# Will this change to a Trainium2 kernel pass its check?

The kernel runs 3 model parts in a row (gptneo, difft, gpt2xl) on the 8 cores of one Trainium2 chip. It is written with Tile and Bass and kept as a source tree under src/, which a build step joins into one file. The check builds it, runs it in the instruction-level simulator with the race detector on, and compares the outputs with a reference. The source before the change passes.

## The change

~~~diff
--- a/src/difft/enter.py
+++ b/src/difft/enter.py
@@ -4,16 +4,17 @@
 from src.common.world import ACT, ALU, AX
 from src.difft.config import CHUNKS, CUT, EPS, HEAD_GAIN, KT, PIECES, WIDTH
 from src.difft.plan import P
-def constants(k):
+def load(k):
     nc, a, ins = k.nc, k.arena, k.ins
     consts.averager(k, "d_mean", WIDTH)
     for n in ("cos", "sin"):
         nc.gpsimd.dma_start(out=a.new(f"d_{n}")[:], in_=ins[P + n][:, :].rearrange("(j p) e -> p j e", p=128))
-    gh, ghb = a.new("d_gh"), a.new("d_ghb")
-    nc.gpsimd.dma_start(out=ghb[:], in_=ins[P + "g_h"][:].partition_broadcast(128))
-    nc.vector.tensor_scalar(out=gh[:], in0=ghb[:], scalar1=HEAD_GAIN, scalar2=None, op0=ALU.mult)
-    lam, x, c = a.new("d_lam"), a.new("d_lamx"), a.new("d_cut")
-    nc.gpsimd.dma_start(out=lam[:].rearrange("p a e -> p (a e)"), in_=ins[P + "lam"][:, :].flatten().partition_broadcast(128))
+    nc.gpsimd.dma_start(out=a.new("d_ghb")[:], in_=ins[P + "g_h"][:].partition_broadcast(128))
+    nc.gpsimd.dma_start(out=a.new("d_lam")[:].rearrange("p a e -> p (a e)"), in_=ins[P + "lam"][:, :].flatten().partition_broadcast(128))
+def constants(k):
+    nc, a = k.nc, k.arena
+    nc.vector.tensor_scalar(out=a.new("d_gh")[:], in0=a.get("d_ghb")[:], scalar1=HEAD_GAIN, scalar2=None, op0=ALU.mult)
+    lam, x, c = a.get("d_lam"), a.new("d_lamx"), a.new("d_cut")
     pairs = lam[:].rearrange("p (a b) e -> p a b e", b=2)
     nc.vector.tensor_tensor(out=x[:], in0=pairs[:, :, 0, :], in1=pairs[:, :, 1, :], op=ALU.mult)
     nc.vector.tensor_reduce(out=c[:, 0:2], in_=x[:], axis=AX.X, op=ALU.add)
--- a/src/difft/plan.py
+++ b/src/difft/plan.py
@@ -7,15 +7,15 @@
 def every(stage):
     return tuple(f"d{s}.{stage}" for s in CHUNKS)
 TILES = {
-    "d_mean": ([128, 128], F32, "d.const", every("mid")),
+    "d_mean": ([128, 128], F32, "d.load", every("mid")),
     "d_gh": ([128, DV], F32, "d.const", every("attn")),
-    "d_ghb": ([128, DV], BF16, "d.const", "d.const"),
-    "d_lam": ([128, 4, DQ], BF16, "d.const", "d.const"),
+    "d_ghb": ([128, DV], BF16, "d.load", "d.const"),
+    "d_lam": ([128, 4, DQ], BF16, "d.load", "d.const"),
     "d_lamx": ([128, 2, DQ], F32, "d.const", "d.const"),
     "d_cut": ([128, 4], F32, "d.const", every("attn")),
-    "d_cos": ([128, 4, 48], BF16, "d.const", every("qkv")),
-    "d_sin": ([128, 4, 48], BF16, "d.const", every("qkv")),
-    "d_h": ([128, KT, 128], BF16, "dA.qkv", every("qkv"), 2),
+    "d_cos": ([128, 4, 48], BF16, "d.load", every("qkv")),
+    "d_sin": ([128, 4, 48], BF16, "d.load", every("qkv")),
+    "d_h": ([128, KT, 128], BF16, "dA.qkv", every("qkv")),
     "d_rope": ([128, 2, 384], F32, "dA.qkv", every("qkv")),
     "d_qk": ([128, 2 * PAIR, DQ], BF16, "dA.qkv", every("qkv"), 2),
     "d_qT": ([DQ, PAIR, 512], BF16, "dA.qkv", every("attn")),
--- a/src/gptneo/config.py
+++ b/src/gptneo/config.py
@@ -7,6 +7,6 @@
 CHUNKS = {"A": A, "B": B}
 PARTS = {"A": A.part("gA", 0, 2), "B": B.part("gB", 2, 2), "C": B.part("gC", 4, 1)}
 PIECES = 2
-NORM_PIECES = 1
+NORM_PIECES = 2
 WHOLE = {"A": "gA", "B": "gB", "C": "gB"}
 
--- a/src/gptneo/mlp.py
+++ b/src/gptneo/mlp.py
@@ -3,17 +3,20 @@
 from src.common.spread import gathered
 from src.common.world import ACT, F32
 from src.gptneo.config import KT, MT, NORM_PIECES, PARTS, PIECES, WHOLE
+AHEAD = 2
 def up(k, chunk):
     nc, a, n = k.nc, k.arena, chunk.name
     hid, w, b = a.new(f"{n}_hid"), k.w["g_wup"], k.vec["gptneo_b_up"]
     x = gathered(k, n, KT, NORM_PIECES)
-    for m in range(MT):
-        out = a.bank("mm", [128, 8, chunk.own], F32)
+    for m0 in range(0, MT, AHEAD):
+        ms = range(m0, m0 + AHEAD)
+        outs = [a.bank("mm", [128, 8, chunk.own], F32) for _ in ms]
         for lo, hi in ((0, KT // 2), (KT // 2, KT)):
-            chain(nc, out, [(w(kt)[:, m * 128 : (m + 1) * 128], x(kt)) for kt in range(lo, hi)], lo == 0, hi == KT)
-            if hi == KT:
-                nc.scalar.activation(out=hid[:, m, :, :], in_=out, func=ACT.Gelu_apprx_tanh, bias=b[:, m : m + 1], scale=1.0)
-            yield
+            for m, out in zip(ms, outs):
+                chain(nc, out, [(w(kt)[:, m * 128 : (m + 1) * 128], x(kt)) for kt in range(lo, hi)], lo == 0, hi == KT)
+                if hi == KT:
+                    nc.scalar.activation(out=hid[:, m, :, :], in_=out, func=ACT.Gelu_apprx_tanh, bias=b[:, m : m + 1], scale=1.0)
+                yield
 def down(k, part):
     a = k.arena
     chunk, own = PARTS[part]
--- a/src/gptneo/norm.py
+++ b/src/gptneo/norm.py
@@ -18,7 +18,7 @@
 def standard(k, chunk):
     for j in chunk.range:
         xn = k.arena.new(f"g_xn{j}")
-        on = "a" if j == chunk.range[-1] else "v"
+        on = "v" if j == chunk.first else "a"
         standardize(k, k.arena.get(f"g_x{j}")[:], xn[:], 128, WIDTH, EPS, on, xn[:])
         yield
 def run(k, chunk):
--- a/src/order.py
+++ b/src/order.py
@@ -1,10 +1,11 @@
 START = """
 +g_x01 +g_gb +g_wq +g_wk +g_wv +g_x234 +g_xown
+d.load
 gA.stat gA.norm
-gA.qkv*2 gA.attn*1 gB.stat*1 gA.qkv*1 gA.attn*1 gA.qkv*1 gB.stat*1 gA.qkv*2 gB.stat
+gA.qkv*2 gA.attn*1 gB.stat*1 gA.qkv*1 gA.attn*1 gB.stat*1 gA.qkv*3 gA.attn*1 gB.stat
 +g_wo +g_wup
-vec.turn gA.attn*2 gB.norm*5 gA.attn*1 gB.norm*5 gA.attn gB.norm
-g.own
+vec.turn gA.attn*1 gB.norm*5 gA.attn*1 gB.norm*5 gA.attn gB.norm
+g.own d.const
 gA.wo
 """
 REST = """
@@ -12,23 +13,23 @@
 gB.qkv*2 gB.attn*1 gB.qkv*1 gA.mid*2 gB.attn*1 gB.qkv*1 gA.mid gB.qkv
 gB.attn*2 gA.up*2 gB.attn*1 gA.up*2 gB.attn*1 gA.up*2 gB.attn*1 gA.up*2 gB.attn
 +d_wqkv +d_wo +d_wgu
-gB.wo d.const
-gA.up*6 gB.mid*1 gA.up gB.mid*1 gA.down*1 gB.mid gA.down
+gB.wo
+gA.up*6 gB.mid*1 gA.up gB.mid*1 gA.down*1 gB.mid gA.down*1
++d_wdown
+gA.down
 gB.up*4 gA.fin*2 gB.up*2 gA.fin*1 gB.up*6 dA.qkv*1 gB.up*2 dA.qkv gB.up
-+d_wdown
-dA.attn*1 gB.down*1 gA.fin*1 dA.attn*1 gB.down*1
-+x_k
-gA.fin dA.attn*1 gB.down*1 dA.attn gB.down*1 dA.wo gB.down
++x_k +x_wqkv
+dA.attn*1 gB.down*1 gA.fin*1 dA.attn*1 gB.down*1 gA.fin dA.attn*1 gB.down*1 dA.attn gB.down*1 dA.wo gB.down
 gC.down*2 dA.mid*1 gC.down*1 dA.mid gC.down
-+x_wqkv
-gB.fin*2 x.cache*2 gB.fin*1 dA.up*2 gC.fin*2 dA.up gC.fin*1 dA.down
-x.cache*3 dB.qkv*2 dA.fin*1 dB.attn*1 dB.qkv dA.fin dB.attn*1 dC.qkv*1 dB.attn*1 dC.qkv gB.fin
-+x_wo x.bias
+gB.fin*2 x.cache*3 gB.fin*1 x.cache*4 dA.up*2 gC.fin*2 dA.up gC.fin*1 dA.down
++x_wo
+dB.qkv*2 dA.fin*1 dB.attn*1 dB.qkv dA.fin dB.attn*1 dC.qkv*1 dB.attn*1 dC.qkv gB.fin
+x.bias
 dC.attn*1 dB.attn*1 gC.fin x.qkv*1 dC.attn*1 dB.attn dC.attn*1
 +x_v
-dB.wo x.qkv dC.attn x.cache
+dB.wo x.qkv dC.attn
+dC.wo x.cache
 +x_wup
-dC.wo
 x.attn*2 dB.mid*1 x.attn*1 dB.mid x.attn*2 dC.mid*1 x.attn*1
 +x_wdown
 dC.mid x.attn
@@ -37,9 +38,8 @@
 dB.down
 x.up
 dC.down
-dB.fin
 x.down
-dC.fin
+dB.fin*1 dC.fin dB.fin
 x.fin
 """
 TEXTS = (START, REST)
--- a/src/stages.py
+++ b/src/stages.py
@@ -99,6 +99,8 @@
         head, what = name.split(".")
         if head == "vec":
             return once(lambda: (k.vec.turn(0), k.vec.turn(1)))
+        if name == "d.load":
+            return once(lambda: d_enter.load(k))
         if name == "d.const":
             return once(lambda: d_enter.constants(k))
         if head == "x":
~~~

## Review

The change moves loads into d.load, makes d_h single-buffered, splits the norm exchange in two pieces, pairs banks in gptneo up, and reorders stages. Which files make up src/?

~~~text
$ wc -l src/*
    1 src/NAME
  206 src/build.py
   86 src/common/arena.py
    1 src/common/bass_.py
   57 src/common/colnorm.py
   23 src/common/consts.py
   24 src/common/ctx.py
   19 src/common/exchange.py
   23 src/common/order.py
   31 src/common/partial.py
    9 src/common/pipeline.py
   28 src/common/rownorm.py
   19 src/common/rows.py
   17 src/common/rsqrt.py
   10 src/common/softmax.py
   23 src/common/spread.py
   75 src/common/stream.py
   14 src/common/total.py
   27 src/common/vectors.py
   35 src/common/world.py
   48 src/difft/attention.py
    8 src/difft/config.py
   30 src/difft/enter.py
   12 src/difft/finish.py
   23 src/difft/mlp.py
   54 src/difft/plan.py
   17 src/difft/proj.py
   41 src/difft/qkv.py
   76 src/gpt2xl/attention.py
   44 src/gpt2xl/cache.py
    8 src/gpt2xl/config.py
   40 src/gpt2xl/enter.py
   60 src/gpt2xl/mlp.py
   15 src/gpt2xl/norm.py
   57 src/gpt2xl/plan.py
   33 src/gptneo/attention.py
   11 src/gptneo/config.py
   14 src/gptneo/finish.py
   21 src/gptneo/mlp.py
   49 src/gptneo/norm.py
   51 src/gptneo/plan.py
   17 src/gptneo/proj.py
   17 src/gptneo/qkv.py
    8 src/main.py
   45 src/order.py
   45 src/schedule.py
  108 src/stages.py
 1680 total
~~~

The listing shows 47 files and 1680 lines, with src/common/arena.py at 86 lines as the likely allocator. How does the arena place tiles, when does it release them, and how does it hand out banks?

~~~text
$ cat -n src/common/arena.py | sed -n '1,80p'
1	import bisect
2	import math
3	import random
4	from concourse import mybir
5	from src.common.world import F32
6	ALIGN = 32
7	BANK = 2048
8	CAPACITY = 212_800
9	def size_of(shape, dtype, bufs):
10	    per = math.prod(shape[1:]) * mybir.dt.size(dtype)
11	    return (per + ALIGN - 1) // ALIGN * ALIGN * bufs
12	def place(rows, names):
13	    placed, out = [], {}
14	    for name in names:
15	        size, born, dies = rows[name]
16	        at = 0
17	        for off, end, b, d in placed:
18	            if b <= dies and born <= d:
19	                if off - at >= size:
20	                    break
21	                at = max(at, end)
22	        bisect.insort(placed, (at, at + size, born, dies))
23	        out[name] = at
24	    return out, max((p[1] for p in placed), default=0)
25	def pack(rows, limit=0, seeds=8, tries=1500):
26	    best = None
27	    for seed in range(1, seeds + 1):
28	        rng = random.Random(seed)
29	        names = sorted(rows, key=lambda n: ((rows[n][1] - rows[n][2]) * rng.uniform(0.7, 1.3), n))
30	        now = place(rows, names)
31	        for i in range(tries):
32	            best = now if best is None or now[1] < best[1] else best
33	            if best[1] <= limit:
34	                return best
35	            name = rng.choice([n for n in names if now[0][n] + rows[n][0] >= now[1] - BANK])
36	            at = names.index(name)
37	            trial = names[:at] + names[at + 1 :]
38	            trial.insert(rng.randrange(at + 1), name)
39	            then = place(rows, trial)
40	            if then[1] <= now[1] + 3000 * (1 - i / tries) * rng.random():
41	                names, now = trial, then
42	    return best
43	def spans(order):
44	    first, last = {"start": -1, "end": len(order)}, {"start": -1, "end": len(order)}
45	    for i, (stage, _) in enumerate(order):
46	        first.setdefault(stage, i)
47	        last[stage] = i
48	    return first, last
49	def rows_of(order, tables):
50	    first, last = spans(order)
51	    table, rows = {}, {}
52	    for part in tables:
53	        for name, (shape, dtype, born, dies, *rest) in part.items():
54	            assert name not in table, name
55	            bufs = rest[0] if rest else 1
56	            table[name] = (shape, dtype, bufs)
57	            end = max(last[d] for d in (dies if isinstance(dies, tuple) else (dies,)))
58	            rows[name] = (size_of(shape, dtype, bufs), first[born], end)
59	            assert first[born] <= end, name
60	    return table, rows
61	class Arena:
62	    def __init__(self, tc, order, tables, banks):
63	        self.tc, self.banks, self.last = tc, banks, {}
64	        self.table, rows = rows_of(order, tables)
65	        self.offsets, self.high = pack(rows, CAPACITY)
66	        assert self.high <= CAPACITY, f"arena: {self.high} bytes of {CAPACITY}"
67	    def open(self, stack):
68	        self.sb = stack.enter_context(self.tc.tile_pool(name="arena", bufs=1))
69	        self.ps = stack.enter_context(self.tc.psum_pool(name="banks", bufs=1))
70	    def new(self, name):
71	        shape, dtype, bufs = self.table[name]
72	        tile = self.sb.tile(list(shape), dtype, name=name, tag=name, bufs=bufs, offset=self.offsets[name])
73	        self.last[name] = tile
74	        return tile
75	    def get(self, name):
76	        return self.last[name] if name in self.last else self.new(name)
77	    def bank(self, group, shape, dtype):
78	        first, count, each = self.banks[group]
79	        flat = self.ps.tile([128, each * BANK // 4], F32, name=f"ps_{group}", tag=group, bufs=count, offset=first * BANK)
80	        if dtype != F32:
~~~

Placement is first-fit packing over stage-index lifetimes with a 212800 byte limit, and new takes a tile at that offset. The packing depends on stage positions. How does src/schedule.py build the order, the banks and the stream of weights?

~~~text
$ cat -n src/schedule.py | sed -n '1,45p'
1	from contextlib import ExitStack
2	from src import order, stages
3	from src.common import colnorm, consts, rownorm, rsqrt, vectors
4	from src.common.arena import Arena
5	from src.common.ctx import Ctx
6	from src.common.order import finished, parse, play
7	from src.common.stream import Stream
8	from src.common.vectors import Vectors
9	from src.common.world import ENGINES
10	from src.difft import enter as d_enter
11	from src.difft import plan as d_plan
12	from src.gpt2xl import enter as x_enter
13	from src.gpt2xl import plan as x_plan
14	from src.gptneo import plan as g_plan
15	BANKS = {"mm": (0, 3, 1), "at": (3, 3, 1), "tp": (6, 2, 1)}
16	ORDERED = ({ENGINES.PE, ENGINES.Activation, ENGINES.DVE, ENGINES.SP}, {ENGINES.PE})
17	def tables():
18	    return [consts.TILES, rownorm.TILES, colnorm.TILES, rsqrt.TILES, vectors.TILES, g_plan.TILES, d_plan.TILES, x_plan.TILES]
19	def constants(k):
20	    ins = k.ins
21	    consts.identity(k, "ident")
22	    consts.masks(k)
23	    k.vec = Vectors(k)
24	    named = lambda layer, names: {layer + n: ins[layer + n] for n in names}
25	    k.vec.load(0, named(g_plan.P, g_plan.VECTORS) | named(d_plan.P, d_plan.VECTORS))
26	    k.vec.load(1, named(x_plan.P, x_plan.VECTORS))
27	    consts.averager(k, "g_mean", 2048)
28	def run(tc, ins, outs):
29	    parts = [parse(t) for t in order.TEXTS]
30	    places = sum(parts, [])
31	    arena = Arena(tc, places, tables(), BANKS)
32	    k = Ctx(tc, ins, outs, arena)
33	    with ExitStack() as stack:
34	        arena.open(stack)
35	        stream = Stream(k)
36	        k.w = stream.weights
37	        for loads in (g_plan.loads, d_plan.loads, x_plan.loads):
38	            loads(stream, ins)
39	        with tc.nc.named_scope("start"):
40	            constants(k)
41	        live, stage = {}, stages.make(k, stream)
42	        for part, engines in zip(parts, ORDERED):
43	            with tc.manual_schedule(engines=engines):
44	                play(k, part, stage, live)
45	        finished(live)
~~~

BANKS gives mm three banks, START orders PE, Activation, DVE and SP by hand, REST orders PE alone. Tables of tiles from the three layers enter one placement. Which tiles does the gptneo plan list, with which lifetimes and buffers?

~~~text
$ cat -n src/gptneo/plan.py | sed -n '1,51p'
1	from src.common import partial, spread, stream as st
2	from src.common.world import BF16, F32, cut
3	from src.gptneo.config import CHUNKS, DH, HEADS, HIDDEN, KT, MT, NORM_PIECES, PARTS, PIECES, WIDTH
4	P = "gptneo_"
5	SPEC = {P + n: cut(2, 1) for n in ("w_q", "w_k", "w_v", "w_up")} | {P + n: cut(2, 0) for n in ("w_o", "w_down")} | {P + "b_up": cut(1, 0)}
6	VECTORS = ("b_o", "g_m", "b_m", "b_down", "b_up")
7	COLS = HEADS * DH
8	TILES = {
9	    "g_mean": ([128, 128], F32, "start", "gB.mid"),
10	    "g_xown": ([80, WIDTH], BF16, "+g_xown", "g.own"),
11	    "g_gb": ([128, 2, KT], BF16, "+g_gb", "+g_gb"),
12	    "g_gbf": ([128, 2, KT], F32, "+g_gb", "gB.norm"),
13	    "g_hT": ([128, KT, 640], BF16, "gA.norm", "gB.qkv"),
14	    "g_qT": ([128, HEADS, 640], BF16, "gA.qkv", "gB.attn"),
15	    "g_kT": ([128, HEADS, 640], BF16, "gA.qkv", "gB.attn"),
16	    "g_v": ([128, 5, COLS], BF16, "gA.qkv", "gB.attn"),
17	    "g_p": ([128, 384], BF16, "gA.attn", "gB.attn", 3),
18	    "g_pT": ([128, 384], BF16, "gA.attn", "gB.attn", 3),
19	    "g_stat": ([128, 3], F32, "gA.attn", "gB.attn", 4),
20	}
21	for n in ("g_wq", "g_wk", "g_wv"):
22	    TILES |= st.rows(n, [128, KT, COLS], BF16, "gB.qkv", 2)
23	TILES |= st.rows("g_wo", [128, HEADS, WIDTH], BF16, "gB.wo")
24	TILES |= st.rows("g_wup", [128, KT, HIDDEN], BF16, "gB.up", 4)
25	TILES |= st.rows("g_wdown", [128, MT, WIDTH], BF16, ("gB.down", "gC.down"), 4)
26	for j in range(5):
27	    s = "AB"[j >= 2]
28	    TILES[f"g_x{j}"] = ([128, WIDTH], BF16, "+g_x01" if j < 2 else "+g_x234", f"g{s}.stat")
29	    TILES[f"g_xn{j}"] = ([128, WIDTH], BF16, f"g{s}.stat", f"g{s}.norm")
30	for s, c in CHUNKS.items():
31	    n = c.name
32	    TILES |= {
33	        f"{n}_res": ([128, c.own, KT], F32, "g.own", "gA.fin" if s == "A" else ("gB.fin", "gC.fin")),
34	        f"{n}_mixT": ([128, HEADS, 8, c.blocks, 16], BF16, f"{n}.attn", f"{n}.wo"),
35	        f"{n}_x1": ([128, c.own, KT], F32, f"{n}.mid", f"{n}.mid"),
36	        f"{n}_hid": ([128, MT, 8, c.own], BF16, f"{n}.up", "gA.down" if s == "A" else ("gB.down", "gC.down")),
37	    }
38	    TILES |= partial.rows(f"{n}1", c, KT, PIECES, f"{n}.wo", f"{n}.mid")
39	    TILES |= spread.rows(n, c, KT, NORM_PIECES, f"{n}.mid", f"{n}.up")
40	for s, (c, _) in PARTS.items():
41	    n = c.name
42	    TILES |= {
43	        f"{n}_y": ([128, c.own, KT], BF16, f"{n}.fin", f"d{s}.mid"),
44	        f"{n}_rows": ([c.own, WIDTH], BF16, f"{n}.fin", f"{n}.fin"),
45	    }
46	    TILES |= partial.rows(f"{n}2", c, KT, PIECES, f"{n}.down", f"{n}.fin")
47	def loads(stream, ins):
48	    for n in ("w_q", "w_k", "w_v"):
49	        stream.add("g_" + n.replace("_", ""), ins[P + n], turned=True)
50	    for n in ("w_o", "w_up", "w_down"):
51	        stream.add("g_" + n.replace("_", ""), ins[P + n])
~~~

NORM_PIECES goes from 1 to 2 in src/gptneo/config.py and gathered reads it. How does src/common/spread.py use the number of pieces?

~~~text
$ cat -n src/common/spread.py | sed -n '1,23p'
1	from src.common.exchange import all_gather
2	from src.common.world import BF16
3	def rows(name, chunk, tiles, pieces, made, used):
4	    per = tiles // pieces
5	    out = {}
6	    for i in range(pieces):
7	        out[f"{name}_h{i}"] = ([128, per, chunk.own], BF16, made, used)
8	        out[f"{name}_all{i}"] = ([128, 8, per, chunk.own], BF16, made, used)
9	    return out
10	class Spread:
11	    def __init__(self, k, name, chunk, tiles, pieces):
12	        self.k, self.name, self.chunk, self.pieces, self.per = k, name, chunk, pieces, tiles // pieces
13	    def tiles(self, piece):
14	        return slice(piece * self.per, (piece + 1) * self.per)
15	    def new(self, piece):
16	        return self.k.arena.new(f"{self.name}_h{piece}")[:]
17	    def send(self, piece, h):
18	        every = self.k.arena.new(f"{self.name}_all{piece}")
19	        all_gather(self.k, every[:].rearrange("p r m t -> p r (m t)"), h.rearrange("p m t -> p (m t)"), (self.chunk.name, piece))
20	def gathered(k, name, tiles, pieces):
21	    every = [k.arena.get(f"{name}_all{i}") for i in range(pieces)]
22	    per = tiles // pieces
23	    return lambda kt: every[kt // per][:, :, kt % per, :]
~~~

Spread.send passes the pair of chunk name and piece as a key to all_gather, and two pieces now give two keys. How does src/difft/qkv.py use d_h, whose buffers fall from two to one, and what does it keep live across its yields?

~~~text
$ cat -n src/difft/qkv.py | sed -n '1,41p'
1	from src.common.ctx import chain
2	from src.common.pipeline import rounds
3	from src.common.world import ALU, BF16, F32
4	from src.difft.config import CHUNKS, DQ, DV, KT, PAIR, PIECES, SCALE
5	def rotate(k, qk, ps, j):
6	    nc, a = k.nc, k.arena
7	    r = a.new("d_rope")
8	    halves = ps.rearrange("p (s e) -> p s e", e=48)
9	    for i, table in enumerate(("d_cos", "d_sin")):
10	        t = a.get(table)[:, j, :].unsqueeze(1).to_broadcast([128, 8, 48])
11	        nc.vector.tensor_tensor(out=r[:, i, :].rearrange("p (s e) -> p s e", e=48), in0=halves, in1=t, op=ALU.mult)
12	    v = r[:].rearrange("p i (s h e) -> p i s h e", h=2, e=48)
13	    out = qk[:].rearrange("p s (h e) -> p s h e", h=2)
14	    nc.vector.tensor_tensor(out=out[:, :, 0, :], in0=v[:, 0, :, 0, :], in1=v[:, 1, :, 1, :], op=ALU.subtract)
15	    nc.vector.tensor_tensor(out=out[:, :, 1, :], in0=v[:, 0, :, 1, :], in1=v[:, 1, :, 0, :], op=ALU.add)
16	def run(k, letter):
17	    nc, a, chunk = k.nc, k.arena, CHUNKS[letter]
18	    w, qT, kT, v = (k.w["d_wqkv"], *(a.get(x) for x in ("d_qT", "d_kT", "d_v")))
19	    pieces = PIECES[letter]
20	    per = KT // pieces
21	    def project(j):
22	        h = a.new("d_h")
23	        for i in range(pieces):
24	            every = a.get(f"{chunk.name}1_all{i}")[:].rearrange("p r m (j t) -> p j m r t", j=chunk.blocks)
25	            k.evac(h[:, i * per : (i + 1) * per, :].rearrange("p m (r t) -> p m r t", r=8), every[:, j - chunk.first], on="va"[i])
26	        ps, pv = a.bank("mm", [128, 2 * PAIR * DQ], F32), a.bank("mm", [128, DV], F32)
27	        chain(nc, ps, [(h[:, kt, :], w(kt)[:, : 2 * PAIR * DQ]) for kt in range(KT)])
28	        chain(nc, pv, [(h[:, kt, :], w(kt)[:, 2 * PAIR * DQ :]) for kt in range(KT)])
29	        k.evac(v[:, j, :], pv, on="a")
30	        qk = a.new("d_qk")
31	        rotate(k, qk, ps, j)
32	        return (qk,)
33	    def turn(j, qk):
34	        blk = slice(j * 128, (j + 1) * 128)
35	        pt = a.bank("tp", [DQ, 2 * PAIR, 128], BF16)
36	        for s in range(2 * PAIR):
37	            nc.tensor.transpose(pt[:, s, :], qk[:, s, :], a.get("ident")[:])
38	        k.evac(qT[:, :, blk], pt[:, :PAIR, :], scale=SCALE, on="v")
39	        k.evac(kT[:, :, blk], pt[:, PAIR:, :], on="a")
40	        return ()
41	    yield from rounds([(j,) for j in chunk.range], project, turn)
~~~

qkv.py's project holds two mm banks per block and mm has three, while the new up would take two for each four yields. Which stages over the whole of src take a bank of which group?

~~~text
$ grep -rnE 'bank\(|^def chain|^CHUNKS|self\.range|self\.blocks|^def rounds|^PIECES' src
src/gptneo/norm.py:28:        ps = a.bank(("tp", "at")[kt % 2], [128, chunk.tokens], BF16)
src/gptneo/norm.py:39:        ps = a.bank("tp", [128, 8, 80], BF16)
src/gptneo/config.py:7:CHUNKS = {"A": A, "B": B}
src/gptneo/config.py:9:PIECES = 2
src/gptneo/mlp.py:11:        out = a.bank("mm", [128, 8, chunk.own], F32)
src/gptneo/attention.py:13:        s = a.bank("at", [128, nk * 128], F32)
src/gptneo/attention.py:22:        ps = a.bank("tp", [128, nk * 128], BF16)
src/gptneo/attention.py:29:        m = a.bank("at", [128, 128], F32)
src/gptneo/qkv.py:9:            ps = a.bank("mm", [128, chunk.tokens], F32)
src/gptneo/qkv.py:14:            ps = a.bank("mm", [128, HEADS * DH], F32)
src/common/world.py:18:        return self.blocks * BLOCK
src/common/world.py:21:        return self.blocks * OWN
src/common/world.py:30:        return range(self.first, self.first + self.blocks)
src/common/partial.py:23:            ps = a.bank("mm", [128, each, n], F32)
src/common/ctx.py:22:def chain(nc, out, pairs, first=True, last=True):
src/common/arena.py:77:    def bank(self, group, shape, dtype):
src/common/colnorm.py:34:        ps = a.bank("at", [128, 2, nt], F32)
src/common/total.py:8:        ps = a.bank("mm", [128, per, own], F32)
src/common/rows.py:8:        ps = a.bank("tp", [own, n * 128], BF16)
src/common/vectors.py:22:        ps = k.arena.bank("tp", [128, 128], BF16)
src/common/pipeline.py:1:def rounds(items, *steps):
src/difft/config.py:6:CHUNKS = {"A": Chunk("dA", 0, 1), "B": Chunk("dB", 1, 2), "C": Chunk("dC", 3, 1)}
src/difft/config.py:7:PIECES = {"A": 1, "B": 1, "C": 1}
src/difft/mlp.py:10:        gate, lift = a.bank("mm", [128, chunk.tokens], F32), a.bank("mm", [128, chunk.tokens], F32)
src/difft/attention.py:13:        s = a.bank("at", [128, nk], F32)
src/difft/attention.py:27:        pt = a.bank("tp", [128, (i + 1) * 128], BF16)
src/difft/attention.py:34:        m = a.bank("at", [128, DV], F32)
src/difft/attention.py:43:        mt = a.bank("tp", [DQ, PAIR, 128], BF16)
src/difft/qkv.py:26:        ps, pv = a.bank("mm", [128, 2 * PAIR * DQ], F32), a.bank("mm", [128, DV], F32)
src/difft/qkv.py:35:        pt = a.bank("tp", [DQ, 2 * PAIR, 128], BF16)
src/gpt2xl/norm.py:9:    ps = a.bank("tp", [128, KT, TOKENS], BF16)
src/gpt2xl/mlp.py:11:    ps = a.bank("mm", [TOKENS, COLS], F32)
src/gpt2xl/mlp.py:23:        ps = a.bank("mm", [n, TOKENS], F32)
src/gpt2xl/mlp.py:34:        ps = a.bank("mm", [n, (hi - lo) * TOKENS], F32)
src/gpt2xl/mlp.py:45:        ps = a.bank("mm", [128, n * TOKENS], F32)
src/gpt2xl/mlp.py:52:        ps = a.bank("mm", [TOKENS, 512], F32)
src/gpt2xl/enter.py:34:        ps = a.bank("mm", [TOKENS, 300], F32)
src/gpt2xl/attention.py:8:    ps = a.bank("tp", [128, 3, PAIRS, SEQS], BF16)
src/gpt2xl/attention.py:23:    st = a.bank("at", [128, 2, GROUPS], F32)
src/gpt2xl/attention.py:29:    new = a.bank("at", [GROUPS, 2], F32)
(45 lines in all)
~~~

The listing prints 40 of its 45 lines, so bank users may be missing from it; in the printed lines total.py and partial.py take mm banks, and dA has one block. With gA.up at 14 steps, how many banks does one step of total take?

~~~text
$ cat -n src/common/total.py | sed -n '1,14p'
1	from src.common.ctx import chain
2	from src.common.world import ALU, F32
3	def add_parts(k, name, tiles, pieces, res, out, then=None):
4	    nc, a = k.nc, k.arena
5	    own, per = out.shape[1], tiles // pieces
6	    for piece in range(pieces):
7	        got = a.get(f"{name}_got{piece}")
8	        ps = a.bank("mm", [128, per, own], F32)
9	        chain(nc, ps.rearrange("p m t -> p (m t)"), [(a.get("ident")[:], got[:, r, :]) for r in range(8)])
10	        ms = slice(piece * per, (piece + 1) * per)
11	        nc.vector.tensor_tensor(out=out[:, :, ms], in0=ps.rearrange("p m t -> p t m"), in1=res[:, :, ms], op=ALU.add)
12	        if then:
13	            then(ms)
14	        yield
~~~

total.add_parts takes one mm bank per step; gA.up at 14 and gB.mid then hold three. For memory, which tiles with which lifetimes does the difft plan list in full?

~~~text
$ cat -n src/difft/plan.py | sed -n '1,54p'
1	from src.common import partial, spread, stream as st
2	from src.common.world import BF16, F32, cut
3	from src.difft.config import CHUNKS, DQ, DV, HIDDEN, KT, MT, PAIR, PIECES, WIDEST, WIDTH
4	P = "difft_"
5	SPEC = {P + n: cut(2, 1) for n in ("w_q", "w_k", "w_v", "w_mgate", "w_mup")} | {P + n: cut(2, 0) for n in ("w_o", "w_mdown")}
6	VECTORS = ("g_a", "g_m")
7	def every(stage):
8	    return tuple(f"d{s}.{stage}" for s in CHUNKS)
9	TILES = {
10	    "d_mean": ([128, 128], F32, "d.const", every("mid")),
11	    "d_gh": ([128, DV], F32, "d.const", every("attn")),
12	    "d_ghb": ([128, DV], BF16, "d.const", "d.const"),
13	    "d_lam": ([128, 4, DQ], BF16, "d.const", "d.const"),
14	    "d_lamx": ([128, 2, DQ], F32, "d.const", "d.const"),
15	    "d_cut": ([128, 4], F32, "d.const", every("attn")),
16	    "d_cos": ([128, 4, 48], BF16, "d.const", every("qkv")),
17	    "d_sin": ([128, 4, 48], BF16, "d.const", every("qkv")),
18	    "d_h": ([128, KT, 128], BF16, "dA.qkv", every("qkv"), 2),
19	    "d_rope": ([128, 2, 384], F32, "dA.qkv", every("qkv")),
20	    "d_qk": ([128, 2 * PAIR, DQ], BF16, "dA.qkv", every("qkv"), 2),
21	    "d_qT": ([DQ, PAIR, 512], BF16, "dA.qkv", every("attn")),
22	    "d_kT": ([DQ, PAIR, 512], BF16, "dA.qkv", every("attn")),
23	    "d_v": ([128, 4, DV], BF16, "dA.qkv", every("attn")),
24	    "d_e": ([128, PAIR, 512], BF16, "dA.attn", every("attn"), 2),
25	    "d_p": ([128, 512], BF16, "dA.attn", every("attn"), 2),
26	    "d_pT": ([128, 512], BF16, "dA.attn", every("attn"), 2),
27	    "d_stat": ([128, PAIR, 3], F32, "dA.attn", every("attn"), 3),
28	    "d_ms": ([128, 2], F32, "dA.attn", every("attn"), 3),
29	    "d_mix": ([128, 2, DV], BF16, "dA.attn", every("attn"), 2),
30	    "d_silu": ([128, 2, WIDEST], F32, "dA.up", every("up"), 2),
31	}
32	TILES |= st.rows("d_wqkv", [128, KT, 576], BF16, every("qkv"), 2)
33	TILES |= st.rows("d_wo", [DQ, PAIR, WIDTH], BF16, every("wo"))
34	TILES |= st.rows("d_wgu", [128, KT, 2 * HIDDEN], BF16, every("up"), 2)
35	TILES |= st.rows("d_wdown", [128, MT, WIDTH], BF16, every("down"))
36	for s, c in CHUNKS.items():
37	    n = c.name
38	    TILES |= {
39	        f"{n}_mixT": ([DQ, PAIR, 8, c.blocks, 16], BF16, f"{n}.attn", f"{n}.wo"),
40	        f"{n}_x1": ([128, c.own, KT], F32, f"{n}.mid", f"{n}.fin"),
41	        f"{n}_hid": ([128, MT, c.tokens], BF16, f"{n}.up", f"{n}.down"),
42	        f"{n}_y": ([128, c.own, KT], BF16, f"{n}.fin", f"{n}.fin"),
43	        f"{n}_rows": ([c.own, WIDTH], BF16, f"{n}.fin", f"{n}.fin"),
44	    }
45	    TILES |= spread.rows(f"{n}1", c, KT, PIECES[s], f"g{s}.fin", f"{n}.qkv")
46	    TILES |= partial.rows(f"{n}1", c, KT, PIECES[s], f"{n}.wo", f"{n}.mid")
47	    TILES |= spread.rows(f"{n}2", c, KT, PIECES[s], f"{n}.mid", f"{n}.up")
48	    TILES |= partial.rows(f"{n}2", c, KT, PIECES[s], f"{n}.down", f"{n}.fin")
49	def loads(stream, ins):
50	    g = lambda n: ins[P + n]
51	    stream.add("d_wqkv", g("w_q"), g("w_k"), g("w_v"))
52	    stream.add("d_wo", g("w_o"))
53	    stream.add("d_wgu", g("w_mgate"), g("w_mup"))
54	    stream.add("d_wdown", g("w_mdown"))
~~~

Which tiles with which lifetimes does the gpt2xl plan list, now that x_wqkv, x_k and x_wo are taken earlier?

~~~text
$ cat -n src/gpt2xl/plan.py | sed -n '1,57p'
1	from src.common import stream as st
2	from src.common.world import BF16, F32, cut
3	from src.gpt2xl.config import COLS, DH, GROUPS, HEADS, HIDDEN, KT, MT, PAD, PAIRS, PAST, SEQS, TOKENS, WIDTH
4	P = "gpt2xl_"
5	SPEC = (
6	    {P + n: cut(2, 1) for n in ("w_q", "w_k", "w_v", "w_o", "w_up")}
7	    | {P + n: cut(1, 0) for n in ("b_q", "b_k", "b_v", "b_up")}
8	    | {P + n: cut(4, 0) for n in ("k_past", "v_past")}
9	    | {P + "w_down": cut(2, 0)}
10	)
11	TILES = {
12	    "x_bqkv": ([TOKENS, 3 * COLS], F32, "x.bias", "x.qkv"),
13	    "x_bo": ([TOKENS, WIDTH], BF16, "x.bias", "x.qkv"),
14	    "x_bdown": ([TOKENS, WIDTH], BF16, "x.bias", "x.up"),
15	    "x_half": ([128, 2], F32, "x.bias", "x.attn"),
16	    "x_k": ([PAST, SEQS * HEADS // 2, DH], BF16, "+x_k", "x.cache"),
17	    "x_kT": ([128, GROUPS, PAST], BF16, "x.cache", "x.attn"),
18	    "x_v": ([PAST, SEQS * HEADS, DH], BF16, "+x_v", "x.attn"),
19	    "x_in": ([64, WIDTH], BF16, "dA.fin", "x.qkv"),
20	    "x_res": ([TOKENS, WIDTH], F32, "x.qkv", "x.fin"),
21	    "x_xn": ([TOKENS, PAD], BF16, "x.qkv", "x.up"),
22	    "x_h": ([128, KT, TOKENS], BF16, "x.qkv", "x.up"),
23	    "x_ht": ([128, KT, TOKENS], F32, "x.qkv", "x.up"),
24	    "x_qkv": ([TOKENS, 3 * COLS], BF16, "x.qkv", "x.qkv"),
25	    "x_mine": ([SEQS, 3 * WIDTH + 64], BF16, "x.qkv", "x.attn"),
26	    "x_qkvT": ([128, 3, PAIRS, SEQS], BF16, "x.attn", "x.attn"),
27	    "x_q2": ([128, GROUPS, 2], BF16, "x.attn", "x.attn"),
28	    "x_qk": ([128, GROUPS], F32, "x.attn", "x.attn"),
29	    "x_sT": ([128, 2, GROUPS], F32, "x.attn", "x.attn"),
30	    "x_s": ([GROUPS, 2, PAST + 1], F32, "x.attn", "x.attn"),
31	    "x_e": ([GROUPS, 2, PAST + 1], F32, "x.attn", "x.attn"),
32	    "x_p": ([GROUPS, 2, PAST + 1], BF16, "x.attn", "x.attn"),
33	    "x_stat": ([GROUPS, 3, 2], F32, "x.attn", "x.attn"),
34	    "x_pT": ([PAST, 2, GROUPS], BF16, "x.attn", "x.attn"),
35	    "x_new": ([GROUPS, 2, DH], BF16, "x.attn", "x.attn"),
36	    "x_newv": ([128, GROUPS], F32, "x.attn", "x.attn"),
37	    "x_mixT": ([128, GROUPS], BF16, "x.attn", "x.attn"),
38	    "x_mixall": ([128, 8, GROUPS], BF16, "x.attn", "x.wo"),
39	    "x_mix": ([128, KT, TOKENS], BF16, "x.wo", "x.wo"),
40	    "x_y": ([TOKENS, COLS], BF16, "x.wo", "x.wo"),
41	    "x_yall": ([TOKENS, WIDTH], BF16, "x.wo", "x.up"),
42	    "x_hid": ([128, MT, TOKENS], BF16, "x.up", "x.down"),
43	    "x_part": ([128, KT * TOKENS], BF16, "x.down", "x.down"),
44	    "x_parts": ([128, 8, KT * TOKENS], BF16, "x.down", "x.fin"),
45	    "x_sum": ([128, KT, TOKENS], F32, "x.fin", "x.fin"),
46	    "x_out": ([TOKENS, WIDTH], BF16, "x.fin", "x.fin"),
47	}
48	TILES |= st.rows("x_wqkv", [128, KT, 3 * COLS], BF16, "x.qkv", 2)
49	TILES |= st.rows("x_wo", [128, KT, COLS], BF16, "x.wo")
50	TILES |= st.rows("x_wup", [128, KT, HIDDEN], BF16, "x.up", 2)
51	TILES |= st.rows("x_wdown", [128, MT, WIDTH], BF16, "x.down")
52	VECTORS = ("g_a", "b_a", "g_m", "b_m", "b_up")
53	def loads(stream, ins):
54	    g = lambda n: ins[P + n]
55	    stream.add("x_wqkv", g("w_q"), g("w_k"), g("w_v"))
56	    for n in ("w_o", "w_up", "w_down"):
57	        stream.add("x_" + n.replace("_", ""), g(n))
~~~

Which numbers and partial tiles fix the bytes live at once and the stream keys?

~~~text
$ grep -rnE '^[A-Z_, ]+ = [0-9H-Z]|_got|_sent|_part|chunk\.name, |, piece\)|gpsimd\.mem|\.memset|CHUNKS = ' src
src/gptneo/proj.py:15:    yield from total.add_parts(k, f"{n}1", KT, PIECES, res, x1, norm.add)
src/gptneo/config.py:2:WIDTH, KT = 2048, 16
src/gptneo/config.py:3:HEADS, DH = 2, 128
src/gptneo/config.py:4:HIDDEN, MT = 1024, 8
src/gptneo/config.py:5:EPS, SCALE = 1e-05, 0.0884
src/gptneo/config.py:7:CHUNKS = {"A": A, "B": B}
src/gptneo/config.py:9:PIECES = 2
src/gptneo/config.py:10:NORM_PIECES = 1
src/gptneo/plan.py:7:COLS = HEADS * DH
src/gptneo/finish.py:9:    yield from total.add_parts(k, f"{n}2", KT, PIECES, a.get(f"{WHOLE[part]}_res")[:, own, :], y, entry.add)
src/common/world.py:6:CORES = 8
src/common/world.py:9:BLOCK = 128
src/common/partial.py:8:        out[f"{name}_sent{i}"] = ([128, 8, each], BF16, made, used)
src/common/partial.py:9:        out[f"{name}_got{i}"] = ([128, 8, each], BF16, made, used)
src/common/partial.py:20:        sent = a.new(f"{name}_sent{piece}")
src/common/partial.py:30:                all_to_all(k, a.new(f"{name}_got{piece}")[:], sent[:], (chunk.name, piece))
src/common/arena.py:6:ALIGN = 32
src/common/arena.py:7:BANK = 2048
src/common/arena.py:8:CAPACITY = 212_800
src/common/colnorm.py:3:WIDEST = 16 * 48
src/common/spread.py:13:    def tiles(self, piece):
src/common/spread.py:15:    def new(self, piece):
src/common/spread.py:19:        all_gather(self.k, every[:].rearrange("p r m t -> p r (m t)"), h.rearrange("p m t -> p (m t)"), (self.chunk.name, piece))
src/common/total.py:3:def add_parts(k, name, tiles, pieces, res, out, then=None):
src/common/total.py:7:        got = a.get(f"{name}_got{piece}")
src/common/stream.py:1:RING = 16
src/common/stream.py:2:DEPTH = 4
src/common/stream.py:3:ROW = 1024
src/common/consts.py:11:    k.nc.gpsimd.memset(t[:], 1.0)
src/common/consts.py:16:    nc.gpsimd.memset(causal[:], 0.0)
src/common/consts.py:18:    nc.gpsimd.memset(far[:], 0.0)
src/common/consts.py:22:    k.nc.gpsimd.memset(t[:], 1.0 / width)
src/common/vectors.py:2:ROWS = 2
src/common/vectors.py:10:        k.nc.gpsimd.memset(rows[:], 0.0)
src/difft/proj.py:16:    yield from total.add_parts(k, f"{n}1", KT, PIECES[letter], y, x1, norm.add)
src/difft/config.py:2:WIDTH, KT = 1536, 12
src/difft/config.py:3:PAIR, DQ, DV = 2, 96, 192
src/difft/config.py:4:HIDDEN, MT = 512, 4
src/difft/config.py:5:EPS, SCALE, HEAD_GAIN, CUT = 1e-05, 0.102062073, 0.4, 0.6
src/difft/config.py:6:CHUNKS = {"A": Chunk("dA", 0, 1), "B": Chunk("dB", 1, 2), "C": Chunk("dC", 3, 1)}
(63 lines in all)
~~~

MT 4 and WIDTH 1536 size d_wdown at 4*1536*2, and partial.py line 30 shares its stream key with Spread; the gpt2xl numbers were cut off. d_wdown now overlaps g_wup, and x_wqkv overlaps g_wdown. Which numbers in gpt2xl/config.py fix x_k, x_wqkv and x_kT for the sum against 212800 bytes?

~~~text
$ grep -rnE . src/gpt2xl/config.py
1:WIDTH, KT, PAD = 1600, 13, 13 * 128
2:TOKENS, SEQS, HEADS, DH, PAST = 48, 6, 25, 64, 128
3:COLS, HIDDEN, MT = 200, 800, 7
4:PAIRS = 13
5:GROUPS = PAIRS * SEQS
6:EPS, SCALE = 1e-05, 0.125
7:def rows_of(kt, width=WIDTH):
8:    return min(128, width - kt * 128)
~~~

SEQS is 6, HEADS 25 and DH 64 in src/gpt2xl/config.py, so x_k is 75*64*2 = 9600 bytes; x_wqkv is 13*600*2 = 15600 and x_kT 78*128*2 = 19968. The packing itself stays open. Does the changed kernel pass the check with this weighed as open?

## Verdict

1. Banks: mm has three banks (schedule.py 15). The new up takes two for each four steps and MT is 8. In the new order gA.up stands at 14 of 16 when gB.mid runs one step, which takes one mm bank (total.py 8) that DVE drains (line 11): three in all. dA.qkv takes two mm banks in its first step, at gB.up 12, where pairs are closed; its turn uses tp. No cycle appears.
2. d_h with one buffer: the next copy waits for the chains that read h (qkv.py 22-28), which stand earlier on PE. Slower, not blocked.
3. Norm pieces: up reads kt // per (spread.py 20-23), so each half reads its own gathered tile. The stream keys are shared with partial.py 30; the library's stream rule was not read, so this is open.
4. d.load before d.const: the plan starts these tiles at d.load, and get returns the same tile (arena.py 75).
5. Memory weighs most: x_wqkv now meets g_wdown, d_wdown meets g_wup, and d_h shrinks by 3072 bytes (12*128*2). The packing against 212800 bytes (arena.py 66) was not computed; likely it fits.

Forecast: passes.

## The check

~~~text
tile_stack_gptneo_difft_gpt2xl.py: 45 modules, 1526 lines
Relative error of output 0 in the simulator: 4.204e-03
Relative error of output 1 in the simulator: 5.961e-03
Relative error of output 2 in the simulator: 7.247e-03
1 passed
~~~

## What the pass rests on

The check passed, with relative errors of 4.204e-03, 5.961e-03 and 7.247e-03. The safety likely rests on the count of three in BANKS for mm, since up now takes two for each four steps. Does the kernel still order its instructions when mm has two banks?

The count three for mm in src/schedule.py line 15 leaves one bank free while gptneo's up holds two half-summed banks. At gA.up step 14 of 16 the order runs gB.mid for one step, and total.py line 8 takes an mm bank. With two banks its chain should wait for a bank that is freed by the Gelu after the second half of gA.up, which stands later in the PE order set by hand: a cycle.

~~~diff
--- a/src/schedule.py
+++ b/src/schedule.py
@@ -12,7 +12,7 @@
 from src.gpt2xl import enter as x_enter
 from src.gpt2xl import plan as x_plan
 from src.gptneo import plan as g_plan
-BANKS = {"mm": (0, 3, 1), "at": (3, 3, 1), "tp": (6, 2, 1)}
+BANKS = {"mm": (0, 2, 1), "at": (3, 3, 1), "tp": (6, 2, 1)}
 ORDERED = ({ENGINES.PE, ENGINES.Activation, ENGINES.DVE, ENGINES.SP}, {ENGINES.PE})
 def tables():
     return [consts.TILES, rownorm.TILES, colnorm.TILES, rsqrt.TILES, vectors.TILES, g_plan.TILES, d_plan.TILES, x_plan.TILES]
~~~

Deadlock at the build: Tile's scheduler likely reports Core 0 waiting for a tile slot of ps_mm in gB.mid, with the two earlier mm tiles held by gA.up; the simulator does not start.

~~~text
tile_stack_gptneo_difft_gpt2xl.py: 45 modules, 1526 lines
E   concourse.bass_interp.DeadlockException: Deadlock detected!
E   Tile x_wqkv.1_2194 (needed by I-5101, InstRemoteWaitInc from src/common/stream.py:26) is waiting for a slot of tag 'x_wqkv.1' (without tag= or offset=, a tile's tag is its name) of pool 'arena' (bufs=1); live tiles on the bytes of that tag's free slots: g_wup.2_619.
E   Tile x_wqkv.0_2167 (needed by I-5096, InstRemoteWaitInc from src/common/stream.py:26) is waiting for a slot of tag 'x_wqkv.0' (without tag= or offset=, a tile's tag is its name) of pool 'arena' (bufs=1); live tiles on the bytes of that tag's free slots: gB1_got1_1554, g_wup.3_638.
E   Tile d_wdown.0_1743 (needed by I-5086, InstRemoteWaitInc from src/common/stream.py:26) is waiting for a slot of tag 'd_wdown.0' (without tag= or offset=, a tile's tag is its name) of pool 'arena' (bufs=1); live tiles on the bytes of that tag's free slots: gA_all1_1124, gB1_got1_1554.
E   Tile dA1_all0_1996 (needed by I-1998, InstRemoteDMABroadcastHostgenTriggerAnt from src/common/exchange.py:4) is waiting for a slot of tag 'dA1_all0' (without tag= or offset=, a tile's tag is its name) of pool 'arena' (bufs=1); live tiles on the bytes of that tag's free slots: gB1_got0_1515.
E   Tile ps_mm_1619 (needed by I-1620, InstMatmult from src/common/ctx.py:24) is waiting for a slot of tag 'mm' of pool 'banks' (bufs=2); all of that tag's slots are held by ps_mm_1597, ps_mm_1598.
E   If the tiles on a line above must be live at the same time, raise bufs= for their tag or give some of them another tag.
E   If tiles on the same bytes must be live at the same time, give one of them other bytes, for example with offset= or a larger ring window.
Core 0 deadlocked waiting for tile slot x_wqkv.1_2194 (space=SB, bytes=921600, tag=Some("x_wqkv.1_arena_95")) in I-5101
Core 0 deadlocked waiting for tile slot x_wqkv.0_2167 (space=SB, bytes=1077248, tag=Some("x_wqkv.0_arena_95")) in I-5096
Core 0 deadlocked waiting for tile slot d_wdown.0_1743 (space=SB, bytes=1572864, tag=Some("d_wdown.0_arena_95")) in I-5086
Core 0 deadlocked waiting for tile slot dA1_all0_1996 (space=SB, bytes=393216, tag=Some("dA1_all0_arena_95")) in I-1998
Core 0 deadlocked waiting for tile slot ps_mm_1619 (space=PSUM, bytes=262144, tag=Some("mm_banks_98")) in I-1620
(cores stuck: [0]; every core's waits and its program are in check.log)
1 failed
~~~

## Why

The changed `up` in src/gptneo/mlp.py takes two mm banks for each four steps, and after gA.up step 14 of 16 both hold half sums. There src/order.py runs one step of gB.mid, and add_parts in src/common/total.py takes a third mm bank; BANKS in src/schedule.py gives mm three. With two, Tile's scheduler deadlocked at the build: ps_mm_1619 waited while ps_mm_1597 and ps_mm_1598 held every mm slot. The message names no stage; gA_all1_1124 and gB1_got0_1515, still live, fit gA.up and gB.mid, so that tie is likely. The runs do not isolate the memory packing or the streams. In these runs the kernel built where mm had a bank free beyond those that gA.up held when gB.mid ran, and deadlocked with mm cut to two.

Read before the verdict: src/common/arena.py:1-80, src/schedule.py:1-45, src/gptneo/plan.py:1-51, src/common/spread.py:1-23, src/difft/qkv.py:1-41, src/common/total.py:1-14, src/difft/plan.py:1-54, src/gpt2xl/plan.py:1-57.
